# Will this change to a Trainium2 kernel pass its check?

The kernel runs 4 model parts in a row (aimv2, gmlpb, mamba370, rnnt) on the 8 cores of one Trainium2 chip. It is written with Tile and Bass and kept as a source tree under src/, which a build step joins into one file. The check builds it, runs it in the instruction-level simulator with the race detector on, and compares the outputs with a reference. The source before the change passes.

## The change

~~~diff
--- a/src/aimv2/dense.py
+++ b/src/aimv2/dense.py
@@ -74,10 +74,9 @@
         gelued = k.act.n
         for _ in range(2):
             turned = turn.copy(nc.vector, k.dve)
-        last = k.pe.n
         end = gate_up.later_out(k, 1, (k.bank[2], k.bank[4]), sums)
         finished(k, "wposT", turned)
-        finished(k, ["bank0", "bank1"], turned, (k.pe, last))
-        finished(k, "bank2", (k.dve, end), (k.pe, last))
-        finished(k, "bank3", (k.act, gelued), (k.pe, last))
+        finished(k, ["bank0", "bank1"], turned)
+        finished(k, "bank2", (k.dve, end))
+        finished(k, "bank3", (k.act, gelued))
 
--- a/src/aimv2/gate_up.py
+++ b/src/aimv2/gate_up.py
@@ -33,18 +33,22 @@
     _sums(k, pair, AHEAD[g], LAST, OWN, False)
 def later(k, g, pair):
     return _sums(k, pair, LATER[g], LAST, D)
+def _tokens(g, bank):
+    return bank[:, 0:D * LATER[g][1]].rearrange("p (i t) -> p i t", t=D)
+def later_tanh(k, g, bank, count):
+    k.pe.hold(k.nc.scalar, count)
+    k.dve.hold(k.nc.scalar)
+    return k.act(k.nc.scalar.activation(k["dth"][:, 0:LATER[g][1]], _tokens(g, bank), ACT.Tanh, scale=0.5))
+def later_mul(k, g, pair, count=0):
+    nc, (f0, cnt) = k.nc, LATER[g]
+    part = k["dpart"][:, 0:cnt]
+    k.dve(nc.vector.scalar_tensor_tensor(part, k["dth"][:, 0:cnt], 1.0, _tokens(g, pair[0]), ALU.add, ALU.mult))
+    k.pe.hold(nc.vector, count)
+    k.dve.hold(nc.vector)
+    return k.dve(nc.vector.scalar_tensor_tensor(k["hid"][:, f0:f0 + cnt, ABC:OWN], part, 0.5, _tokens(g, pair[1]), ALU.mult, ALU.mult))
 def later_out(k, g, pair, counts):
-    nc, (f0, cnt) = k.nc, LATER[g]
-    view = [p[:, 0:D * cnt].rearrange("p (i t) -> p i t", t=D) for p in pair]
-    th, part = k["dth"][:, 0:cnt], k["dpart"][:, 0:cnt]
-    k.pe.hold(nc.scalar, counts[0])
-    k.dve.hold(nc.scalar)
-    c = k.act(nc.scalar.activation(th, view[0], ACT.Tanh, scale=0.5))
-    k.act.hold(nc.vector, c)
-    k.dve(nc.vector.scalar_tensor_tensor(part, th, 1.0, view[0], ALU.add, ALU.mult))
-    k.pe.hold(nc.vector, counts[1])
-    k.dve.hold(nc.vector)
-    return k.dve(nc.vector.scalar_tensor_tensor(k["hid"][:, f0:f0 + cnt, ABC:OWN], part, 0.5, view[1], ALU.mult, ALU.mult))
+    k.act.hold(k.nc.vector, later_tanh(k, g, pair[0], counts[0]))
+    return later_mul(k, g, pair, counts[1])
 def gate_up(k, ready, behind):
     nc, act, dve, hid = k.nc, k.act, k.dve, k["hid"]
     banks = Ring([(k.bank[2 * i], k.bank[2 * i + 1]) for i in range(2)])
--- a/src/aimv2/plan.py
+++ b/src/aimv2/plan.py
@@ -41,7 +41,7 @@
     "sg1": (W + 40768, [128, 3, OWN], BF16),
     "x1p": (W + 39808, [ABC, 512], F32),
     "dth": (W + 15488, [128, 5, D], BF16),
-    "dpart": (W + 55968, [128, 5, D], F32),
+    "dpart": (W + 39808, [128, 5, D], F32),
     "xo_0": (W + 59136, [ABC, DIM], BF16),
     "xo_1": (W + 61184, [128, 512], BF16),
     "gm_0": (W + 62208, [ABC, DIM], BF16),
--- a/src/common/outputs.py
+++ b/src/common/outputs.py
@@ -29,13 +29,12 @@
     mark = k.nc.dram_tensor("mark", [1, 16], BF16)
     with k.tc.issue_after(k.nc.sync.dma_start(out=mark[:, :], in_=k["recv5_1"][0:1, 0, 0, 0:16]).ins):
         store(k, k.outs[1], y1[:])
-def late(k):
-    y0, = gather(k, ("y0_all", 768, 1024, _tokens(k["y0_0"], ABC)))
+def late(k, after):
+    with k.tc.issue_after(after.ins):
+        y0, y2, rest, y3 = gather(k, ("y0_all", 768, 1024, _tokens(k["y0_0"], ABC)), ("y2_all", 512, 1024, _tokens(k["y2"], AB)),
+                                  ("y0_rest", 512, 1024, _last(k["y0_1"])), ("y3_all", 480, 512, _halves(k["y3"])))
     store(k, k.outs[0][0:768, :], y0[:])
-    y2, = gather(k, ("y2_all", 512, 1024, _tokens(k["y2"], AB)))
     store(k, k.outs[2], y2[:])
-    rest, = gather(k, ("y0_rest", 512, 1024, _last(k["y0_1"])))
     store(k, k.outs[0][768:1280, :], rest[:])
-    y3, = gather(k, ("y3_all", 480, 512, _halves(k["y3"])))
     store(k, k.outs[3], y3[:], by=None)
 
--- a/src/gmlpb/dense_out.py
+++ b/src/gmlpb/dense_out.py
@@ -1,4 +1,5 @@
-from src.aimv2.down import first_part, release, rest_out, rest_sums
+from src.aimv2 import gate_up
+from src.aimv2.down import first_part, first_pieces, release, rest_out, rest_sums
 from src.common.dims import ABC, ALU, LN_EXP
 from src.common.pe import Feed, warm
 from src.common.section import behind, finished, section
@@ -21,23 +22,30 @@
                     dve.hold(nc.tensor, dve(nc.vector.tensor_tensor(prod[half, tiles], k["recv3_1"][half].rearrange("p (j i) t -> p i j t", i=2)[:, i], u[half, tiles], ALU.mult)))
             if g == 0:
                 dve.hold(nc.sync)
-                k.stream.issue("rback0")
+                k.stream.issue("down11")
             for t in range(4 * g, 4 * g + 4):
                 mm = nc.tensor.matmul(k.bank[5][0:ABC, :], prod[:, t, :], k[f"wout{t // 6}"][:, t % 6, :], start=False, stop=t == 11)
         c = pe(mm)
+        multiplied = gate_up.later_mul(k, 2, k.bank[0:2])
+        finished(k, "hid", (dve, multiplied))
         for h in range(2):
             k.stream.release(f"wout{h}", pe, c)
         pe.hold(nc.vector, c)
         added = dve(nc.vector.tensor_tensor(y[:], k.bank[5][0:ABC, :], k["y0_0"][:, 0:512], ALU.add))
         finished(k, "y1", (dve, added))
-        rest = Feed(rest_sums(k, k.bank[0], 0, 8))
-        rest.take(2)
+        first = Feed(first_pieces(k, 1, k.bank[7], 0, 16))
+        first.take(8)
         sent = norm_in(k, added, k.bank[6])
         finished(k, "send4", (dve, sent))
+        dve.hold(nc.tensor, multiplied)
         copied = turned(k, added, k.bank[1])
         finished(k, "y1T", (k.act, copied))
+        first.drain()
+        summed = pe.n
+        rest = Feed(rest_sums(k, k.bank[0], 0, 8))
+        rest.drain()
+        pe.hold(nc.vector, summed)
         first_part(k, k.bank[7])
-        rest.drain()
         summed = pe.n
         release(k, 0)
         last = warm(k, k.bank[4], 1, 64)
--- a/src/gmlpb/spatial.py
+++ b/src/gmlpb/spatial.py
@@ -1,5 +1,4 @@
 from src.aimv2 import gate_up
-from src.aimv2.down import first_sums
 from src.common.dims import ALU
 from src.common.section import behind, finished, section
 from src.gmlpb.config import parts
@@ -24,13 +23,11 @@
                 copied.append((k.dve, k.dve(nc.vector.scalar_tensor_tensor(k[f"send3_{q}"][:, 4 * th:4 * th + 4, :], out, k["ucols"][:, 12 + q:13 + q], off, ALU.mult, ALU.add))))
         for q in range(2):
             finished(k, f"send3_{q}", copied[2 * q + 1])
-        for b in range(4):
-            finished(k, f"bank{b}", (pe, pe.n), copied[b])
+        for b in range(2, 4):
+            finished(k, f"bank{b}", copied[b])
         behind(k)
         k.dve.hold(nc.vector)
         tap_diagonals(k)
-        sums = gate_up.later(k, 2, (k.bank[5], k.bank[6]))
-        gate_up.later_out(k, 2, (k.bank[5], k.bank[6]), sums)
-        last = first_sums(k, 1, k.bank[7], 0, 8)
-        finished(k, "bank7", (pe, last))
+        k.dve.hold(nc.tensor, copied[1][1])
+        gate_up.later_tanh(k, 2, k.bank[0], gate_up.later(k, 2, k.bank[0:2])[0])
 
--- a/src/mamba370/sequence.py
+++ b/src/mamba370/sequence.py
@@ -16,7 +16,7 @@
         p, mix, part = Project(k, s), Mix(k, s, bank[5:7]), Partial(k, s)
         in_order(k, s)
         s.need(nc.sync, "in4")
-        k.stream.issue("rup0")
+        k.stream.issue("rwo")
         rows = biases(k, k.io[0])
         p.dense("3", bank[1])
         steps.sizes(k, s, bank[7])
@@ -73,20 +73,18 @@
         link.values(k, s, bank[7])
         mix.near(2)
         mix.product(0)
-        s.need(nc.tensor, "behind")
-        tail = Feed(first_pieces(k, 1, bank[0], 8))
-        tail.take(2)
         mix.cut(3)
         mix.join(1)
         mix.far(2)
         mix.product(1)
-        tail.take(2)
         p.silu("z1")
         p.tanh("z0")
         mix.near(3)
         mix.join(2)
         mix.far(3)
         mix.product(2)
+        tail = Feed(first_pieces(k, 1, bank[0], 16))
+        s.need(nc.tensor, "behind")
         tail.take(3)
         p.silu("z0")
         mix.finish(0)
@@ -94,6 +92,7 @@
         for t in range(4):
             part.product(t, 0)
         tail.take(3)
+        summed = k.pe.n
         mix.join(3)
         mix.product(3)
         mix.finish(1)
@@ -108,6 +107,7 @@
         for t in range(4, 8):
             part.product(t, 0, 1)
             part.out(t, *(act if t % 2 else dve))
+        first_out(k, 1, bank[0], count=summed)
         finished(k, "pre", s.at["C0"])
         finished(k, "u", s.at["K1"])
         finished(k, [f"th{n}" for n in range(4)], s.at["Uz0"])
@@ -116,8 +116,6 @@
             finished(k, f"send5_{i}", *[s.at[f"O{t}"] for t in tiles], *([s.at["Q"]] if i == 1 else []))
         k.stream.release("mwo", *s.at["Y7"])
         behind(k)
-        tail.drain()
-        first_out(k, 1, bank[0])
         s.need(nc.tensor, "O3")
         warm(k, k.bank[7], 1)
 
--- a/src/rnnt/last.py
+++ b/src/rnnt/last.py
@@ -4,7 +4,7 @@
 from src.common.section import behind, finished, section
 from src.mamba370 import own
 from src.rnnt import drive, loop, mlp
-LOADS = {0: "rup1", 1: "rdn0", 3: "rdn1"}
+LOADS = {0: "rup0", 2: "rup1", 4: "rdn0", 6: "rdn1"}
 def last(k):
     nc = k.nc
     with section(k, "last"):
@@ -38,14 +38,14 @@
             if i == 8:
                 mlp.early(k, k.dve.n)
             if i == 9:
-                warm(k, k.bank[3], 2)
+                warm(k, k.bank[2], 2)
         def after(i):
             if i in (0, 4):
                 own.rows_out(k, at["rows"], k.bank[2], i // 4)
+            if i == 2:
+                at["second"] = own.add(k, scale, k.bank[3], at["sums"], "y2T1")
             if i == 7:
                 rest_out(k, k.bank[0], at["rest"], "y0_1")
-            if i == 2:
-                at["second"] = own.add(k, scale, k.bank[3], at["sums"], "y2T1")
         end = loop.loop(k, driven, first_n, between, after)
         nc.scalar.preload_act_table_set(LN_EXP)
         end = mlp.mlp(k, end)
--- a/src/rnnt/mlp.py
+++ b/src/rnnt/mlp.py
@@ -19,7 +19,7 @@
     nc, pe, act, dve = k.nc, k.pe, k.act, k.dve
     x, wide = _input(k), lambda t: t.unsqueeze(1).to_broadcast([128, 4, 64])
     bo = column(k, "rnnt_b_o", 4).unsqueeze(2).to_broadcast([128, 4, 64])
-    warm(k, k.bank[3], 1)
+    warm(k, k.bank[2], 1)
     pe.hold(nc.vector, c)
     c = dve(nc.vector.tensor_tensor(k["rxb"][:], x, bo, ALU.add))
     dve(nc.vector.tensor_tensor(k["x3"][:], x, bo, ALU.add))
@@ -27,7 +27,7 @@
     for j in range(4):
         last = nc.tensor.matmul(k.bank[1][:, 0:64], k["ones"][:], k["rxb"][:, j, :], start=j == 0, stop=j == 3)
     c = pe(last)
-    warm(k, k.bank[3], 3)
+    warm(k, k.bank[2], 3)
     pe.hold(nc.vector, c)
     dve.hold(nc.vector)
     c = dve(nc.vector.scalar_tensor_tensor(k["xc"][:], wide(k.bank[1][:, 0:64]), -1 / DIM, k["x3"][:], ALU.mult, ALU.add))
@@ -46,7 +46,7 @@
     for part in ("rxb", "xlo"):
         for j in range(4):
             _rows(k, j // 2, slice(128 * (j % 2), 128 * (j % 2) + 128), k[part][:, j, :], k["ident"][:], part == "rxb" and j % 2 == 0)
-    warm(k, k.bank[3], 2)
+    warm(k, k.bank[2], 2)
     dve.hold(nc.vector, gained)
     g, b = k["xg"], column(k, "rnnt_b_m", 4)
     dve(nc.vector.tensor_tensor(g[:], g[:], wide(k["xrs"][:]), ALU.mult))
--- a/src/schedule.py
+++ b/src/schedule.py
@@ -11,18 +11,17 @@
 from src.rnnt.last import last
 from src.rnnt import loads as rnnt_loads
 LOADS = [*gmlpb_loads.POSITION, *aimv2_loads.FIRST, *mamba_loads.W_IN, gmlpb_loads.W_OUT[0], *aimv2_loads.DOWN[0], *gmlpb_loads.W_IN,
-         gmlpb_loads.W_OUT[1], aimv2_loads.DOWN[1][0], *mamba_loads.W_OUT, rnnt_loads.GATES[2], *aimv2_loads.DOWN[1][1:], rnnt_loads.GATES[3],
-         *rnnt_loads.GATES[:2], *rnnt_loads.DENSE]
+         gmlpb_loads.W_OUT[1], *aimv2_loads.DOWN[1][:2], *mamba_loads.W_OUT, aimv2_loads.DOWN[1][2], *rnnt_loads.GATES[2:], *rnnt_loads.GATES[:2],
+         *rnnt_loads.DENSE]
 SLOT = [*range(14), 1,
         0, 2, 3,
         14,
         4, 5, 6,
         7, 0, 2,
-        8,
-        9, 13, 2,
-        10, 11, 12,
-        7, 14,
-        1, 8, 0, 3, 4]
+        8, 9, 10,
+        13, 11,
+        2, 12, 7, 14,
+        1, 8, 0, 3, 9]
 def run(k):
     attention(k)
     turn = "R e S t -> S e R t"
@@ -36,9 +35,12 @@
     arrived = k.nc.gpsimd.tensor_copy(k["ghalf"][0:1, 0:1], k["recv4"][0:1, 0, 0, 0:1])
     early = outputs.gather_early(k, arrived)
     sequence(k)
-    for h in range(2):
-        exchange.send(k, *[(k[f"recv5_{i}"][:], k[f"send5_{i}"][:], "R p S q l -> S p R q l") for i in range(2 * h, 2 * h + 2)])
+    part = lambda i: (k[f"recv5_{i}"][:], k[f"send5_{i}"][:], "R p S q l -> S p R q l")
+    exchange.send(k, part(0), part(1))
+    arrived = k.nc.gpsimd.tensor_copy(k["ghalf"][0:1, 1:2], k["recv5_1"][0:1, 0, 0, 0:1])
+    with k.tc.issue_after(arrived.ins):
+        exchange.send(k, part(2), part(3))
     outputs.store_early(k, *early)
     last(k)
-    outputs.late(k)
+    outputs.late(k, arrived)
 
~~~

## Review

The change moves dpart to W + 39808, splits later_out, reorders loads and slots, and merges late gathers. Which tiles in src/aimv2/plan.py lie at W + 39808 and beside it, and what offsets bound them?

~~~text
$ cat -n src/aimv2/plan.py | sed -n '1,80p'
1	from src.aimv2.config import DIM, T, TILES
2	from src.common.arena import CONST, EXTRA, RECV
3	from src.common.arena import WORK as W
4	from src.common.dims import ABC, BF16, D, F32, OWN
5	XN, PT = 4, 8
6	PLAN = {
7	    "hT": (W, [128, 8, T], BF16),
8	    "wqkv": (W + 20480, [128, 3, 8, 128], BF16),
9	    "qT": (W + 26624, [128, T], BF16),
10	    "kT": (W + 29184, [128, T], BF16),
11	    "v": (W + 31744, [128, 10, 132], BF16),
12	    "garows": (W + 34400, [128, 8], BF16),
13	    "ga": (W + 34400 + 256, [128, 8], F32),
14	    "stats1": (W + 34688, [128, 2, 16], F32),
15	    "junk": (W + 34816, [128, DIM], BF16),
16	    "squares": (W + 31744, [128, DIM], BF16),
17	    **{f"xn{i}": (W + 36864 + 2048 * i, [128, DIM], BF16) for i in range(XN)},
18	    **{f"xt{i}": (W + 45056 + 2048 * i, [128, DIM], BF16) for i in range(TILES)},
19	    **{f"pT{i}": (W + 38912 + 1024 * i, [128, 512], BF16) for i in range(PT)},
20	    "diag": (W + 47104, [128, 4, 128], BF16),
21	    "nmb0": (W + 48128, [128, 512], BF16),
22	    "nmb1": (W + 49152, [128, 512], BF16),
23	    "mixn": (W + 50176, [128, 4, 128], BF16),
24	    "send1a": (RECV + 14848, [128, 8, ABC], BF16),
25	    "send1b": (EXTRA + 6144, [128, 8, D], BF16),
26	    "mx": (CONST + 5216, [128, 10, 4], F32),
27	    "nm": (CONST + 5376, [128, 10], F32),
28	    "rinv": (CONST + 5440, [128, 12], F32),
29	    "recv1a": (RECV, [128, 8, ABC], BF16),
30	    "recv1b": (RECV + 1536, [128, 8, D], BF16),
31	    "x1_0": (W, [ABC, DIM], F32),
32	    "x1_1": (W + 4096, [128, 512], F32),
33	    "h2_0": (W + 6144, [ABC, DIM], BF16),
34	    "h2_1": (W + 8192, [128, 512], BF16),
35	    "h2T": (W + 9216, [128, 8, OWN], BF16),
36	    "y0_0": (W + 12352, [ABC, DIM], BF16),
37	    "y0_1": (W + 14400, [128, 512], BF16),
38	    "stats2": (W + 15424, [128, 16], F32),
39	    "hid": (W + 32768, [128, 22, OWN], BF16),
40	    "sg0": (W + 39808, [128, 3, OWN], BF16),
41	    "sg1": (W + 40768, [128, 3, OWN], BF16),
42	    "x1p": (W + 39808, [ABC, 512], F32),
43	    "dth": (W + 15488, [128, 5, D], BF16),
44	    "dpart": (W + 55968, [128, 5, D], F32),
45	    "xo_0": (W + 59136, [ABC, DIM], BF16),
46	    "xo_1": (W + 61184, [128, 512], BF16),
47	    "gm_0": (W + 62208, [ABC, DIM], BF16),
48	    "gm_1": (W + 64256, [128, 512], BF16),
49	}
~~~

The changed plan puts dpart, sg0 and x1p all at W + 39808, and hid below from W + 32768. The hazards are dpart against x1p and other work tiles, and the bank lifetimes. How does src/gmlpb/dense_out.py use banks 0, 1 and 7?

~~~text
$ cat -n src/gmlpb/dense_out.py | sed -n '1,60p'
1	from src.aimv2.down import first_part, release, rest_out, rest_sums
2	from src.common.dims import ABC, ALU, LN_EXP
3	from src.common.pe import Feed, warm
4	from src.common.section import behind, finished, section
5	from src.mamba370.own import norm_in, turned
6	def dense_out(k):
7	    nc, pe, dve = k.nc, k.pe, k.dve
8	    with section(k, "gmlpb_out"):
9	        nc.scalar.preload_act_table_set(LN_EXP)
10	        prod, y = k["prod"], k["y1"]
11	        u, row = k["uT"], slice(96, 97)
12	        k.stream.ready(nc.tensor, "wout0", "wout1")
13	        nc.tensor.matmul(k.bank[5][0:ABC, :], k["ones"][row, 0:ABC], k["brow"][row, 0:512], start=True, stop=False)
14	        for g in range(3):
15	            tiles = slice(4 * g, 4 * g + 4)
16	            if g < 2:
17	                dve.hold(nc.tensor, dve(nc.vector.tensor_tensor(prod[:, tiles], k["recv3_0"][:, tiles], u[:, tiles], ALU.mult)))
18	            else:
19	                for i in range(2):
20	                    half = slice(64 * i, 64 * i + 64)
21	                    dve.hold(nc.tensor, dve(nc.vector.tensor_tensor(prod[half, tiles], k["recv3_1"][half].rearrange("p (j i) t -> p i j t", i=2)[:, i], u[half, tiles], ALU.mult)))
22	            if g == 0:
23	                dve.hold(nc.sync)
24	                k.stream.issue("rback0")
25	            for t in range(4 * g, 4 * g + 4):
26	                mm = nc.tensor.matmul(k.bank[5][0:ABC, :], prod[:, t, :], k[f"wout{t // 6}"][:, t % 6, :], start=False, stop=t == 11)
27	        c = pe(mm)
28	        for h in range(2):
29	            k.stream.release(f"wout{h}", pe, c)
30	        pe.hold(nc.vector, c)
31	        added = dve(nc.vector.tensor_tensor(y[:], k.bank[5][0:ABC, :], k["y0_0"][:, 0:512], ALU.add))
32	        finished(k, "y1", (dve, added))
33	        rest = Feed(rest_sums(k, k.bank[0], 0, 8))
34	        rest.take(2)
35	        sent = norm_in(k, added, k.bank[6])
36	        finished(k, "send4", (dve, sent))
37	        copied = turned(k, added, k.bank[1])
38	        finished(k, "y1T", (k.act, copied))
39	        first_part(k, k.bank[7])
40	        rest.drain()
41	        summed = pe.n
42	        release(k, 0)
43	        last = warm(k, k.bank[4], 1, 64)
44	        k.pool(nc.gpsimd.memset(k["pre"][:, :, 0:4], 0.0))
45	        rest_out(k, k.bank[0], summed, "x1_1")
46	        finished(k, ["bank0", "bank1", "bank5", "bank6", "bank7"], (pe, summed), (dve, dve.n), (k.act, copied))
47	        finished(k, "bank4", (pe, last))
48	        behind(k)
~~~

What do first_pieces, first_part, rest_sums and release in src/aimv2/down.py read, write and wait for?

~~~text
$ cat -n src/aimv2/down.py | sed -n '1,80p'
1	from src.common.dims import ABC, ALU, D
2	from src.common.pe import Feed
3	from src.common.section import finished
4	TILES = 22
5	def first_pieces(k, n, bank, lo=0, hi=TILES, cols=slice(0, 512), late=(TILES, 0)):
6	    nc = k.nc
7	    for f in range(lo, hi):
8	        if f == late[0]:
9	            k.dve.hold(nc.tensor, late[1])
10	        k.stream.ready(nc.tensor, f"down{n}{f // 8}")
11	        last = nc.tensor.matmul(bank[0:ABC, cols], k["hid"][:, f, 0:ABC], k[f"down{n}{f // 8}"][:, f % 8, cols], start=f == lo, stop=f == hi - 1)
12	        if f == hi - 1:
13	            k.pe(last)
14	        yield
15	def first_sums(k, *args, **kwargs):
16	    Feed(first_pieces(k, *args, **kwargs)).drain()
17	    return k.pe.n
18	def first_part(k, bank):
19	    finished(k, ["x1_0", "x1p"], (k.dve, k.dve(k.nc.vector.tensor_tensor(k["x1p"][:], bank[0:ABC, :], k["x1_0"][:, 512:1024], ALU.add))))
20	def first_out(k, n, bank, cols=slice(0, 512), count=None):
21	    k.pe.hold(k.nc.vector, count)
22	    place = slice(512 * n + cols.start, 512 * n + cols.stop)
23	    x = k["x1p"][:, cols] if n else k["x1_0"][:, place]
24	    c = k.dve(k.nc.vector.tensor_tensor(k["y0_0"][:, place], bank[0:ABC, cols], x, ALU.add))
25	    finished(k, "y0_0", (k.dve, c))
26	    return c
27	def rest_sums(k, bank, lo, hi):
28	    nc = k.nc
29	    for f in range(lo, hi):
30	        for n in range(2):
31	            k.stream.ready(nc.tensor, f"down{n}{f // 8}")
32	            last = nc.tensor.matmul(bank[D * n:D * n + D, :], k["hid"][:, f, ABC:ABC + D], k[f"down{n}{f // 8}"][:, f % 8, :], start=f == lo, stop=f == hi - 1)
33	        if f == hi - 1:
34	            k.pe(last)
35	        if f % 2:
36	            yield
37	def release(k, *pieces):
38	    for j in pieces:
39	        for n in range(2):
40	            k.stream.release(f"down{n}{j}", k.pe, k.pe.n)
41	def rest_out(k, bank, count, name):
42	    k.pe.hold(k.nc.vector, count)
43	    finished(k, name, (k.dve, k.dve(k.nc.vector.tensor_tensor(k[name][:], bank[:], k["x1_1"][:], ALU.add))))
~~~

The pieces of down.py show that first_part reads bank 7 with no wait of its own. The finished call in first_part covers x1_0 and x1p together. Which waits stand on dpart, sg0, hid and the banks in src/aimv2/gate_up.py before the change?

~~~text
$ cat -n src/aimv2/gate_up.py | sed -n '1,80p'
1	from src.common.dims import ABC, ACT, ALU, D, OWN
2	from src.common.lanes import Ring
3	AHEAD = [(0, 3), (3, 3)]
4	WHOLE = [(6, 2)]
5	PART = [(8, 5), (13, 5), (18, 4)]
6	GROUPS = AHEAD + WHOLE + PART
7	LATER = [(8, 4), (12, 5), (17, 5)]
8	FIRST, LAST, ALL = (0, ABC), (ABC, D), (0, OWN)
9	def _weight(k, which, f):
10	    if f < 20:
11	        name = f"{('gate', 'up')[which]}{f // 4}"
12	        return name, k[name][:, :, 128 * (f % 4):128 * (f % 4) + 128]
13	    return "gu5", k["gu5"][:, which, :, 128 * (f - 20):128 * (f - 20) + 128]
14	def _sums(k, pair, tiles, tokens, width, free=True):
15	    (f0, cnt), (t0, n) = tiles, tokens
16	    for f in range(f0, f0 + cnt):
17	        counts = []
18	        for which in range(2):
19	            name, w = _weight(k, which, f)
20	            k.stream.ready(k.nc.tensor, name)
21	            at = width * (f - f0) + (t0 if width == OWN else 0)
22	            for kt in range(8):
23	                last = k.nc.tensor.matmul(pair[which][:, at:at + n], w[:, kt, :], k["h2T"][:, kt, t0:t0 + n], start=kt == 0, stop=kt == 7)
24	            if f == f0 + cnt - 1 or f % 4 == 3:
25	                counts.append(k.pe(last))
26	        if free and (f % 4 == 3 or f == 21):
27	            for m in ("gate", "up") if f < 20 else ():
28	                k.stream.release(f"{m}{f // 4}", k.pe, k.pe.n)
29	            if f == 21:
30	                k.stream.release("gu5", k.pe, k.pe.n)
31	    return counts
32	def ahead(k, g, pair):
33	    _sums(k, pair, AHEAD[g], LAST, OWN, False)
34	def later(k, g, pair):
35	    return _sums(k, pair, LATER[g], LAST, D)
36	def later_out(k, g, pair, counts):
37	    nc, (f0, cnt) = k.nc, LATER[g]
38	    view = [p[:, 0:D * cnt].rearrange("p (i t) -> p i t", t=D) for p in pair]
39	    th, part = k["dth"][:, 0:cnt], k["dpart"][:, 0:cnt]
40	    k.pe.hold(nc.scalar, counts[0])
41	    k.dve.hold(nc.scalar)
42	    c = k.act(nc.scalar.activation(th, view[0], ACT.Tanh, scale=0.5))
43	    k.act.hold(nc.vector, c)
44	    k.dve(nc.vector.scalar_tensor_tensor(part, th, 1.0, view[0], ALU.add, ALU.mult))
45	    k.pe.hold(nc.vector, counts[1])
46	    k.dve.hold(nc.vector)
47	    return k.dve(nc.vector.scalar_tensor_tensor(k["hid"][:, f0:f0 + cnt, ABC:OWN], part, 0.5, view[1], ALU.mult, ALU.mult))
48	def gate_up(k, ready, behind):
49	    nc, act, dve, hid = k.nc, k.act, k.dve, k["hid"]
50	    banks = Ring([(k.bank[2 * i], k.bank[2 * i + 1]) for i in range(2)])
51	    for lane, c in ready:
52	        lane.hold(nc.tensor, c)
53	    sg_read = {}
54	    for g, (f0, cnt) in enumerate(GROUPS):
55	        pair = banks.take(nc.tensor)
56	        tokens, width = (FIRST, OWN) if g < 2 else (ALL, OWN) if g < 3 else (FIRST, ABC)
57	        read = _sums(k, pair, (f0, cnt), tokens, width, g < 3)
58	        sg = k[f"sg{g % 2}"][:].rearrange("p i t -> p (i t)")[:, 0:width * cnt].rearrange("p (i t) -> p i t", t=width)
59	        view = [p[:, 0:width * cnt].rearrange("p (i t) -> p i t", t=width) for p in pair]
60	        k.pe.hold(nc.scalar, read[0])
61	        if g >= 2:
62	            dve.hold(nc.scalar, sg_read[g - 2])
63	        c = act(nc.scalar.activation(sg, view[0], ACT.Silu))
64	        act.hold(nc.vector, c)
65	        k.pe.hold(nc.vector, read[1])
66	        sg_read[g] = dve(nc.vector.tensor_tensor(hid[:, f0:f0 + cnt, 0:width], sg, view[1], ALU.mult))
67	        banks.give((act, c), (dve, sg_read[g]))
68	        behind(g)
69	    return [sg_read[g] for g in range(len(GROUPS))]
~~~

Which engines read banks 0 to 3 in src/gmlpb/spatial.py, and what does copied hold for each bank?

~~~text
$ cat -n src/gmlpb/spatial.py | sed -n '1,40p'
1	from src.aimv2 import gate_up
2	from src.aimv2.down import first_sums
3	from src.common.dims import ALU
4	from src.common.section import behind, finished, section
5	from src.gmlpb.config import parts
6	from src.mamba370.weights import tap_diagonals
7	def spatial(k):
8	    nc, pe = k.nc, k.pe
9	    with section(k, "gmlpb_spatial"):
10	        recv, wposT = k["recv2"], k["wposT"]
11	        copied, started = [], False
12	        for q in range(2):
13	            for th in range(2):
14	                ps = k.bank[2 * q + th]
15	                for c in range(8):
16	                    for rows, cols in parts(q):
17	                        mm = nc.tensor.matmul(ps[rows, 0:384], recv[:, c, cols], wposT[:, c, 384 * th:384 * th + 384], start=c == 0, stop=c == 7)
18	                    if not started:
19	                        started = True
20	                        pe.hold(nc.sync, pe(mm))
21	                        k.stream.issue("down10")
22	                pe.hold(nc.vector, pe(mm))
23	                out, off = (t.rearrange("p (c t) -> p c t", c=4) for t in (ps[:, 0:384], k["goff"][:, q, 384 * th:384 * th + 384]))
24	                copied.append((k.dve, k.dve(nc.vector.scalar_tensor_tensor(k[f"send3_{q}"][:, 4 * th:4 * th + 4, :], out, k["ucols"][:, 12 + q:13 + q], off, ALU.mult, ALU.add))))
25	        for q in range(2):
26	            finished(k, f"send3_{q}", copied[2 * q + 1])
27	        for b in range(4):
28	            finished(k, f"bank{b}", (pe, pe.n), copied[b])
29	        behind(k)
30	        k.dve.hold(nc.vector)
31	        tap_diagonals(k)
32	        sums = gate_up.later(k, 2, (k.bank[5], k.bank[6]))
33	        gate_up.later_out(k, 2, (k.bank[5], k.bank[6]), sums)
34	        last = first_sums(k, 1, k.bank[7], 0, 8)
35	        finished(k, "bank7", (pe, last))
~~~

Which calls in src/aimv2/dense.py access banks 0 to 3 last, and where are turned, end and gelued set?

~~~text
$ cat -n src/aimv2/dense.py | sed -n '1,80p'
1	from src.aimv2 import gate_up
2	from src.aimv2.down import first_out, first_sums
3	from src.aimv2.project import Own
4	from src.common import vectors
5	from src.common.dims import ACT, GELU, LN_EXP, SILU
6	from src.common.section import finished, section
7	from src.gmlpb import dense_in
8	from src.gmlpb.loads import constants
9	from src.gmlpb.position import Turn, pad
10	from src.mamba370 import weights
11	ISSUE = {0: "wout0", 1: "down01", 2: "win1", 4: "win2", 5: "win0"}
12	def dense(k):
13	    nc = k.nc
14	    with section(k, "aimv2_dense"):
15	        own, turn = Own(k), Turn(k)
16	        rows = constants(k, k.io[0])
17	        k.stream.issue("gu5")
18	        own.last_sums()
19	        own.sums(0)
20	        own.last_root()
21	        c = own.sums(1)
22	        k.pe.hold(nc.sync, c)
23	        k.stream.issue("wpg")
24	        ready = [own.last_turn(k.bank[6])]
25	        own.root()
26	        turn.tiles(k.bank[4:6], 0)
27	        for lane, c in ready:
28	            lane.hold(nc.tensor, c)
29	        gate_up.ahead(k, 0, (k.bank[0], k.bank[1]))
30	        ready += own.turn((k.bank[7], k.bank[6]))
31	        gate_up.ahead(k, 1, (k.bank[2], k.bank[3]))
32	        k.stream.take(nc.vector)
33	        nc.scalar.preload_act_table_set(SILU)
34	        for _ in range(2):
35	            copied = turn.copy(nc.scalar, k.act)
36	        def behind(g):
37	            if g == 0:
38	                vectors.turn(k, k.bank[6:8])
39	                pad(k, nc.vector, k.dve, "wposT")
40	            if g in ISSUE:
41	                k.stream.issue(ISSUE[g])
42	            if g == 1:
43	                weights.halves(k)
44	            if 2 <= g <= 4:
45	                weights.fold(k, g - 2)
46	        ready = gate_up.gate_up(k, ready, behind)
47	        nc.scalar.preload_act_table_set(LN_EXP)
48	        k.act(nc.scalar.activation(k["hf"][:], k["hdt"][:, 1, :], ACT.Exp))
49	        copied[0].hold(nc.tensor, copied[1])
50	        k.dve.hold(nc.tensor, ready[-2])
51	        pieces = [(k.bank[0], slice(0, 384)), (k.bank[4], slice(384, 512))]
52	        counts = [first_sums(k, 0, bank, cols=cols, late=(gate_up.GROUPS[-1][0], ready[-1])) for bank, cols in pieces]
53	        sums = gate_up.later(k, 0, (k.bank[1], k.bank[2]))
54	        ready = dense_in.norm_in(k, [(lambda i=i, p=p: first_out(k, 0, *p, counts[i]), p[1]) for i, p in enumerate(pieces)], k.bank[4])
55	        k.stream.issue("wout1")
56	        nc.scalar.preload_act_table_set(GELU)
57	        left = gate_up.later_out(k, 0, (k.bank[1], k.bank[2]), sums)
58	        k.io[0].hold(nc.tensor, rows)
59	        k.io[0].hold(nc.vector, rows)
60	        done = dense_in.second_half(k, ready, [k.bank[b] for b in (0, 4, 1)], left)
61	        nc.scalar.preload_act_table_set(LN_EXP)
62	        c = dense_in.norm_second(k, done)
63	        ready = dense_in.rstd_second(k, c)
64	        send = dense_in.scale_second(k, ready)
65	        finished(k, "gvn", (k.dve, send))
66	        nc.scalar.preload_act_table_set(GELU)
67	        banks = [k.bank[b] for b in (3, 6, 7)]
68	        k.act.hold(nc.tensor, done[0])
69	        counts = dense_in.first_half(k, banks)
70	        k.act.hold(nc.tensor, done[2])
71	        turn.tiles(k.bank[0:2], 2)
72	        sums = gate_up.later(k, 1, (k.bank[2], k.bank[4]))
73	        dense_in.gelu_first(k, counts, banks)
74	        gelued = k.act.n
75	        for _ in range(2):
76	            turned = turn.copy(nc.vector, k.dve)
77	        last = k.pe.n
78	        end = gate_up.later_out(k, 1, (k.bank[2], k.bank[4]), sums)
79	        finished(k, "wposT", turned)
80	        finished(k, ["bank0", "bank1"], turned, (k.pe, last))
~~~

The dpart tile moved to W + 39808. Which other plans place a tile between W + 38000 and W + 43999, and so could share its bytes?

~~~text
$ grep -rnE 'W(ORK)? \+ (3[2-9]|4[0-3])[0-9]{3}\b' src
src/aimv2/plan.py:12:    "garows": (W + 34400, [128, 8], BF16),
src/aimv2/plan.py:13:    "ga": (W + 34400 + 256, [128, 8], F32),
src/aimv2/plan.py:14:    "stats1": (W + 34688, [128, 2, 16], F32),
src/aimv2/plan.py:15:    "junk": (W + 34816, [128, DIM], BF16),
src/aimv2/plan.py:17:    **{f"xn{i}": (W + 36864 + 2048 * i, [128, DIM], BF16) for i in range(XN)},
src/aimv2/plan.py:19:    **{f"pT{i}": (W + 38912 + 1024 * i, [128, 512], BF16) for i in range(PT)},
src/aimv2/plan.py:39:    "hid": (W + 32768, [128, 22, OWN], BF16),
src/aimv2/plan.py:40:    "sg0": (W + 39808, [128, 3, OWN], BF16),
src/aimv2/plan.py:41:    "sg1": (W + 40768, [128, 3, OWN], BF16),
src/aimv2/plan.py:42:    "x1p": (W + 39808, [ABC, 512], F32),
src/gmlpb/plan.py:10:    "goff": (W + 41728, [128, 2, T], F32),
src/mamba370/plan.py:6:    "dtap": (W + 41856, [128, 16, 128], BF16),
~~~

The grep showed goff from W + 41728 and dtap from W + 41856, above dpart; x1p and sg0 share its start. Which tiles lie at W + 15000 to W + 16999, where dth must now live into dense_out?

~~~text
$ grep -rnE 'def place|def __getitem__|W(ORK)? \+ (1[2-6])[0-9]{3}\b' src
src/aimv2/plan.py:36:    "y0_0": (W + 12352, [ABC, DIM], BF16),
src/aimv2/plan.py:37:    "y0_1": (W + 14400, [128, 512], BF16),
src/aimv2/plan.py:38:    "stats2": (W + 15424, [128, 16], F32),
src/aimv2/plan.py:43:    "dth": (W + 15488, [128, 5, D], BF16),
src/aimv2/attend.py:66:    def place(self, b):
src/common/kit.py:7:    def __getitem__(self, b):
src/common/kit.py:26:    def place(self, name, offset, shape, dtype=BF16):
src/common/kit.py:31:    def __getitem__(self, name):
src/common/arena.py:18:    def place(self, name, offset, shape, dtype=BF16):
src/gmlpb/plan.py:5:WPP = [W + 12352, W + 13888, W + 16640, W + 18176, *(EXTRA + 1536 * i for i in range(4))]
src/gmlpb/plan.py:8:    "y1": (W + 15552, [ABC, DIM], BF16),
src/mamba370/plan.py:8:    "hn": (W + 16896, [AB, 512], BF16),
src/mamba370/plan.py:26:    "fd1": (W + 16896, [128, 1280], BF16),
src/build.py:181:    def place(name):
~~~

The grep showed y1 at W + 15552, [ABC, DIM], in src/gmlpb/plan.py, starting inside the 640 bytes that dth fills from W + 15488; dense_out names y1 at its line 10. In dense_out, later_mul reads dth before y1 is written, both by nc.vector. What do lines 76 to 130 of src/mamba370/sequence.py set for the out of bank 0?

~~~text
$ cat -n src/mamba370/sequence.py | sed -n '76,130p'
76	        s.need(nc.tensor, "behind")
77	        tail = Feed(first_pieces(k, 1, bank[0], 8))
78	        tail.take(2)
79	        mix.cut(3)
80	        mix.join(1)
81	        mix.far(2)
82	        mix.product(1)
83	        tail.take(2)
84	        p.silu("z1")
85	        p.tanh("z0")
86	        mix.near(3)
87	        mix.join(2)
88	        mix.far(3)
89	        mix.product(2)
90	        tail.take(3)
91	        p.silu("z0")
92	        mix.finish(0)
93	        part.square(0)
94	        for t in range(4):
95	            part.product(t, 0)
96	        tail.take(3)
97	        mix.join(3)
98	        mix.product(3)
99	        mix.finish(1)
100	        part.square(1)
101	        for t in range(4):
102	            part.product(t, 1)
103	        part.out(0, *dve)
104	        part.out(1, *act)
105	        part.squares()
106	        part.out(2, *dve)
107	        part.out(3, *act)
108	        for t in range(4, 8):
109	            part.product(t, 0, 1)
110	            part.out(t, *(act if t % 2 else dve))
111	        finished(k, "pre", s.at["C0"])
112	        finished(k, "u", s.at["K1"])
113	        finished(k, [f"th{n}" for n in range(4)], s.at["Uz0"])
114	        finished(k, "bmd", (k.io[0], rows))
115	        for i, tiles in enumerate(PIECES):
116	            finished(k, f"send5_{i}", *[s.at[f"O{t}"] for t in tiles], *([s.at["Q"]] if i == 1 else []))
117	        k.stream.release("mwo", *s.at["Y7"])
118	        behind(k)
119	        tail.drain()
120	        first_out(k, 1, bank[0])
121	        s.need(nc.tensor, "O3")
122	        warm(k, k.bank[7], 1)
~~~

Which waits precede each issue in src/rnnt/last.py, and where do banks 0, 2 and 3 get written and read?

~~~text
$ cat -n src/rnnt/last.py | sed -n '1,70p'
1	from src.aimv2.down import release, rest_out, rest_sums
2	from src.common.dims import LN_EXP, SIGMOID
3	from src.common.pe import Feed, warm
4	from src.common.section import behind, finished, section
5	from src.mamba370 import own
6	from src.rnnt import drive, loop, mlp
7	LOADS = {0: "rup1", 1: "rdn0", 3: "rdn1"}
8	def last(k):
9	    nc = k.nc
10	    with section(k, "last"):
11	        nc.scalar.preload_act_table_set(LN_EXP)
12	        drive.bias_columns(k)
13	        state = loop.first(k, k.bank[5])
14	        drive.biases(k, state)
15	        first_n = loop.early(k, state)
16	        padded = k.pool(nc.gpsimd.memset(k["trC"][:], 0.0))
17	        own.add_up(k, 0, k.bank[2])
18	        scale = own.scale(k, k.bank[3])
19	        summed = own.add_up(k, 1, k.bank[2])
20	        nc.scalar.preload_act_table_set(SIGMOID)
21	        ready = own.add(k, scale, k.bank[2], summed, "y2T0")
22	        driven = drive.drive(k, ready)
23	        k.pool.hold(nc.vector, padded)
24	        at, rest = {}, Feed(rest_sums(k, k.bank[0], 8, 22))
25	        def between(i):
26	            if i in LOADS:
27	                k.pe.hold(nc.sync)
28	                k.stream.issue(LOADS[i])
29	            if i in (0, 4):
30	                at["rows"] = own.rows(k, at.get("second", ready), k.bank[2], f"y2T{i // 4}")
31	            if i in (1, 2):
32	                at["sums"] = own.add_up(k, i + 1, k.bank[3])
33	            if i:
34	                rest.take(1)
35	            if i == 7:
36	                at["rest"] = k.pe.n
37	                release(k, 1, 2)
38	            if i == 8:
39	                mlp.early(k, k.dve.n)
40	            if i == 9:
41	                warm(k, k.bank[3], 2)
42	        def after(i):
43	            if i in (0, 4):
44	                own.rows_out(k, at["rows"], k.bank[2], i // 4)
45	            if i == 7:
46	                rest_out(k, k.bank[0], at["rest"], "y0_1")
47	            if i == 2:
48	                at["second"] = own.add(k, scale, k.bank[3], at["sums"], "y2T1")
49	        end = loop.loop(k, driven, first_n, between, after)
50	        nc.scalar.preload_act_table_set(LN_EXP)
51	        end = mlp.mlp(k, end)
52	        finished(k, "y3", (k.dve, end))
53	        behind(k)
~~~

The warm bank moves from 3 to 2. Which banks does src/rnnt/mlp.py read and write between its warm calls?

~~~text
$ cat -n src/rnnt/mlp.py | sed -n '1,80p'
1	from src.common.dims import ACT, ALU, SEQ, STEPS
2	from src.common.pe import mm, warm
3	from src.common.norms import rstd
4	from src.common.vectors import column
5	from src.rnnt.config import DIM, EARLY
6	def _input(k):
7	    return k.bank[7][:, 0:256].rearrange("p (j t) -> p j t", j=4)
8	def _trail(k, lo, hi, last):
9	    for j in range(4):
10	        for kt in range(4):
11	            out = mm(k, _input(k)[:, j, lo:hi], k["rwo"][:, kt, 128 * j:128 * j + 128], k["trC"][:, kt, lo:hi], False, last and kt == 3)
12	    return k.pe(out)
13	def early(k, ready):
14	    k.dve.hold(k.nc.tensor, ready)
15	    k.stream.ready(k.nc.tensor, "rwo")
16	    mm(k, _input(k), k["ident"][:], k["y2T0"][:], True)
17	    _trail(k, 0, EARLY, False)
18	def norm(k, c):
19	    nc, pe, act, dve = k.nc, k.pe, k.act, k.dve
20	    x, wide = _input(k), lambda t: t.unsqueeze(1).to_broadcast([128, 4, 64])
21	    bo = column(k, "rnnt_b_o", 4).unsqueeze(2).to_broadcast([128, 4, 64])
22	    warm(k, k.bank[3], 1)
23	    pe.hold(nc.vector, c)
24	    c = dve(nc.vector.tensor_tensor(k["rxb"][:], x, bo, ALU.add))
25	    dve(nc.vector.tensor_tensor(k["x3"][:], x, bo, ALU.add))
26	    dve.hold(nc.tensor, c)
27	    for j in range(4):
28	        last = nc.tensor.matmul(k.bank[1][:, 0:64], k["ones"][:], k["rxb"][:, j, :], start=j == 0, stop=j == 3)
29	    c = pe(last)
30	    warm(k, k.bank[3], 3)
31	    pe.hold(nc.vector, c)
32	    dve.hold(nc.vector)
33	    c = dve(nc.vector.scalar_tensor_tensor(k["xc"][:], wide(k.bank[1][:, 0:64]), -1 / DIM, k["x3"][:], ALU.mult, ALU.add))
34	    dve.hold(nc.scalar, c)
35	    squared = act(nc.scalar.activation(k["xsq"][:], k["xc"][:], ACT.Square))
36	    low = dve(nc.vector.tensor_tensor(k["xlo"][:], k["x3"][:], k["rxb"][:], ALU.subtract))
37	    dve.hold(nc.vector, c)
38	    for j in range(4):
39	        gained = dve(nc.vector.tensor_scalar(k["xg"][:, j], k["xc"][:, j], column(k, "rnnt_g_m", 4)[:, j:j + 1], None, ALU.mult))
40	    act.hold(nc.tensor, squared)
41	    for j in range(4):
42	        last = nc.tensor.matmul(k.bank[0][:, 0:64], k["ones"][:], k["xsq"][:, j, :], start=j == 0, stop=j == 3)
43	    c = pe(last)
44	    act.hold(nc.vector, rstd(k, k["xrs"][:], k.bank[0][:, 0:64], [(pe, c)], 1 / DIM))
45	    dve.hold(nc.tensor, low)
46	    for part in ("rxb", "xlo"):
47	        for j in range(4):
48	            _rows(k, j // 2, slice(128 * (j % 2), 128 * (j % 2) + 128), k[part][:, j, :], k["ident"][:], part == "rxb" and j % 2 == 0)
49	    warm(k, k.bank[3], 2)
50	    dve.hold(nc.vector, gained)
51	    g, b = k["xg"], column(k, "rnnt_b_m", 4)
52	    dve(nc.vector.tensor_tensor(g[:], g[:], wide(k["xrs"][:]), ALU.mult))
53	    dve.hold(nc.vector)
54	    for j in range(4):
55	        c = dve(nc.vector.tensor_scalar(k["rhT"][:, j], g[:, j], b[:, j:j + 1], None, ALU.add))
56	    return c
57	def up(k, ready):
58	    nc, pe, act, dve, bias = k.nc, k.pe, k.act, k.dve, column(k, "rnnt_b_mup", 16)
59	    k.stream.ready(nc.tensor, "rup0", "rup1", "rdn0", "rdn1")
60	    done = []
61	    for g in range(4):
62	        bank = k.bank[2 + g]
63	        for i in range(4):
64	            f = 4 * g + i
65	            for kt in range(4):
66	                dve.hold(nc.tensor, ready - 3 + kt)
67	                last = nc.tensor.matmul(bank[:, 64 * i:64 * i + 64], k[f"rup{f // 8}"][:, kt, 128 * (f % 8):128 * (f % 8) + 128], k["rhT"][:, kt], start=kt == 0, stop=kt == 3)
68	        c = pe(last)
69	        out = k["rhid"][:, 4 * g:4 * g + 4, :]
70	        if g % 2:
71	            pe.hold(nc.vector, c)
72	            dve.hold(nc.vector)
73	            dve(nc.vector.tensor_tensor(k["rtmp"][:], bank[:, 0:256].rearrange("p (i t) -> p i t", i=4), bias[:, 4 * g:4 * g + 4].unsqueeze(2).to_broadcast([128, 4, 64]), ALU.add))
74	            dve.hold(nc.vector)
75	            done.append((dve, dve(nc.vector.tensor_scalar(out, k["rtmp"][:], 0.0, None, ALU.max))))
76	        else:
77	            pe.hold(nc.scalar, c)
78	            for i in range(4):
79	                last = nc.scalar.activation(out[:, i], bank[:, 64 * i:64 * i + 64], ACT.Relu, bias=bias[:, 4 * g + i:4 * g + i + 1])
80	            done.append((act, act(last)))
~~~

Bank 2 also carries the rows of own.py at steps 0 and 4. Which lines of src/mamba370/own.py hold an engine, name a lane or read a bank, and which engine runs rows_out?

~~~text
$ grep -rnE 'def |hold|bank|nc\.|k\.(pe|act|dve)|return' src/mamba370/own.py
6:def norm_in(k, ready, bank):
7:    nc, dve, act, y, st = k.nc, k.dve, k.act, k["y1"], k["mstats"]
8:    dve.hold(nc.vector, ready)
9:    c = dve(nc.vector.scalar_tensor_tensor(k["mjunk"][:], y[0:AB, :], 1 / 512, y[0:AB, :], ALU.mult, ALU.mult, accum_out=st[0:AB, 0:1]))
10:    act.hold(nc.vector, rstd(k, st[0:AB, 1:2], st[0:AB, 0:1], [(dve, c)]))
11:    c = dve(nc.vector.tensor_scalar(k["hn"][:], y[0:AB, :], st[0:AB, 1:2], None, ALU.mult))
12:    dve.hold(nc.tensor, c)
13:    view, c = flip(k, bank, k["hn"][:], AB, 4)
14:    return flip_out(k, k["send4"][:], view, c)
15:def turned(k, ready, bank):
16:    k.dve.hold(k.nc.tensor, ready)
17:    view, c = flip(k, bank, k["y1"][0:AB, :], AB, 4)
18:    k.pe.hold(k.nc.scalar, c)
19:    return k.act(k.nc.scalar.copy(k["y1T"][:], view))
20:def scale(k, bank):
22:        last = mm(k, bank[:, 0:AB], k["ones"][:], k["recv5_1"][:, c, 2, :], c == 0, c == CORES - 1)
23:    return rstd(k, k["mrs"][:], bank[:, 0:AB], [(k.pe, k.pe(last))], 1 / INNER)
24:def add_up(k, piece, bank):
25:    out = _tiles(bank)[:, 2 * (piece % 2):2 * (piece % 2) + 2]
28:    return k.pe(last)
29:def _tiles(bank):
30:    return bank[:, 0:4 * AB].rearrange("p (t a) -> p t a", t=4)
31:def add(k, scale, bank, count, name):
32:    nc, dve, part = k.nc, k.dve, k["mpart"]
33:    k.act.hold(nc.vector, scale)
34:    k.pe.hold(nc.vector, count)
35:    dve(nc.vector.tensor_tensor(part[:], _tiles(bank), k["mrs"][:].unsqueeze(1).to_broadcast([128, 4, AB]), ALU.mult))
36:    dve.hold(nc.vector)
37:    return dve(nc.vector.tensor_tensor(k[name][:], part[:], k["y1T"][:], ALU.add))
38:def rows(k, ready, bank, name):
39:    k.dve.hold(k.nc.tensor, ready)
40:    ps = bank[:].bitcast(BF16)
42:        last = k.nc.tensor.transpose(ps[0:AB, 128 * t:128 * t + 128], k[name][:, t, :], k["ident"][:])
43:    return k.pe(last)
44:def rows_out(k, count, bank, half):
45:    k.pe.hold(k.nc.vector, count)
46:    finished(k, "y2", (k.dve, k.dve(k.nc.vector.tensor_copy(k["y2"][:, 512 * half:512 * half + 512], bank[:].bitcast(BF16)[0:AB, 0:512]))))
~~~

In last.py, mlp.early at step 8 holds nc.tensor on the current DVE count, which follows rows_out(4) on nc.vector, before the warm on bank 2. The body of _rows was not shown. No hazard among those worked through has come out as firing. Does the changed kernel build, run clean and match the reference?

## Verdict

1. The change splits later_out into later_tanh and later_mul, moves dpart and loads, carries 16 tiles of down in bank 7 and merges the late gathers.
2. dpart fills 5*64*4 = 1280 bytes from W + 39808 (the numeric D is likely 64), below goff at W + 41728. In dense, sg0 and sg1 precede it: later_tanh holds nc.scalar on DVE, then later_out holds nc.vector on ACT. In dense_out, x1p is written after multiplied, bank 7's drain and pe.hold.
3. The overlap that weighs most is dth at W + 15488 with y1 at W + 15552. y1 is named first but written after later_mul reads dth, both on nc.vector; the second multiply waits for the first. How the simulator treats the earlier naming was not read; likely harmless.
4. In dense_out, norm_in holds nc.tensor on a DVE count later than multiplied, which guards banks 0 and 1 before turned and rest_sums; the hold on multiplied comes after it. In spatial, copied[1] guards them before later.
5. Six takes finish f = 16 to 21, so summed covers bank 0.
6. mlp.early holds PE on DVE after rows_out(4), before warm on bank 2; up restarts bank 2, so _rows likely lies elsewhere.
7. The lowering of issue_after was not read and stays open; a cycle looks unlikely.

Forecast: passes.

## The check

~~~text
tile_stack_aimv2_gmlpb_mamba370_rnnt.py: 52 modules, 2214 lines
Relative error of output 0 in the simulator: 3.362e-03
Relative error of output 1 in the simulator: 5.265e-03
Relative error of output 2 in the simulator: 7.131e-03
Relative error of output 3 in the simulator: 8.382e-03
1 passed
~~~

## What the pass rests on

The check passed, with the largest relative error 8.382e-03 on output 3. The later sums of spatial.py now overwrite banks 0 and 1, which nc.vector reads into send3_0, and one added hold on nc.tensor stands between. Does the race detector object when that hold alone is taken away?

In src/gmlpb/spatial.py the hold of nc.tensor on copied[1][1] makes PE wait until nc.vector has read banks 0 and 1 into send3_0, before gate_up.later(k, 2, ...) writes those banks. In the lines read, _sums holds PE on stream arrivals alone. The pe.hold on nc.vector orders the other direction. Without the hold, the matmuls into bank 0 or bank 1 are unordered with the DVE reads, and the race detector should stop the run with RaceCondition.

~~~diff
--- a/src/gmlpb/spatial.py
+++ b/src/gmlpb/spatial.py
@@ -28,6 +28,5 @@
         behind(k)
         k.dve.hold(nc.vector)
         tap_diagonals(k)
-        k.dve.hold(nc.tensor, copied[1][1])
         gate_up.later_tanh(k, 2, k.bank[0], gate_up.later(k, 2, k.bank[0:2])[0])
 
~~~

The build should succeed and the run should stop on bank 0 or bank 1, likely between a PE matmul of _sums in gate_up.py line 23 and the DVE read in spatial.py.

~~~text
tile_stack_aimv2_gmlpb_mamba370_rnnt.py: 52 modules, 2213 lines
E   concourse.bass_interp.WorkerRaceCondition: Worker process crashed during simulation: 1 (exit code 1), 2 (exit code 1), 3 (exit code 1), 4 (exit code 1), 5 (exit code 1), 6 (exit code 1), 8 (exit code 1)
E   Worker 1 raised bass_rust.PsumBankConflict: PSUM bank conflict (core 0): PE WRITE(bank0) and the earlier DVE READ(bank0) both use PSUM bank 0, partitions 0-31, and nothing orders them: the earlier instruction is DVE instruction #157 and engine PE is only synchronized with DVE instructions through #156. Two engines may not access one 2048-byte PSUM bank within the same 32-partition quadrant at the same time, reads included and whether or not their bytes overlap (here partitions 0-127 on DVE and 0-127 on PE): the bank is one single-ported RAM per partition and the hardware does not arbitrate. On trn2 the NEFF runs to completion and NRT reports TRAINIUM_NC_ERROR_TYPE_PSUM_COLLISION (NRT_EXEC_COMPLETED_WITH_ERR, code 1004), a colliding read can return corrupted data and a colliding Activation or DVE write is mostly dropped; measured for every pairing of a PE write, an Activation read or write and a DVE read or write in one block, clean across quadrants and across banks. Order the two with a semaphore wait, or put them on different banks. (neuron-cc's scheduler fences such pairs, in a
E   Prior Instruction I-2433 : DVE TensorScalarPtr wait:S[DMAHOSTGEN0_88]>=16 out=[dt.bfloat16@timed_kernel/send3_0_2432_set:[[768, 128], [1, 384]]] in=[dt.float32@bank0_set:[[512, 128], [1, 384]], dt.float32@timed_kernel/ucols_1582_set+12:[[14, 128], [1, 1]], dt.float32@timed_kernel/goff_1228_set:[[1536, 128], [1, 384]]] op0=AluOpType.mult reverse0=False op1=AluOpType.add reverse1=False apply_transpose=False is_tensor_scalar_addr=False is_scalar_tensor_tensor=True is_tensor_tensor_scan=False negate_second_output=False  update:S[dve]++1 layer=timed_kernel
E   Current Instruction I-2504 :  PE Matmult out=[dt.float32@bank0_set:[[512, 128], [1, 64]]] in=[dt.bfloat16@timed_kernel/h2T_1377_set+96:[[1280, 128], [1, 64]], dt.bfloat16@timed_kernel/gate4_170_set+128:[[4096, 128], [1, 128]]] start_tensor_calc=True stop_tensor_calc=False tile_size=(128, 128) tile_position=(0, 0)  layer=timed_kernel
E   Prior READ AP: PhysicalAccessPattern(ap=[[512, 128], [1, 384]], offset=0, dtype=dt.float32, dynamic_ap_info=None, memref='bank0', memsetref='bank0_set', shape_register=None, bass_ap=None)
E   Current WRITE AP: PhysicalAccessPattern(ap=[[512, 128], [1, 64]], offset=0, dtype=dt.float32, dynamic_ap_info=None, memref='bank0', memsetref='bank0_set', shape_register=None, bass_ap=None)
E   Prior Instruction Traceback:
E     File "test_sim_stack_aimv2_gmlpb_mamba370_rnnt.py", line 1161, in test_tile_stack_aimv2_gmlpb_mamba370_rnnt
E       _rtest()
E     File "test_sim_stack_aimv2_gmlpb_mamba370_rnnt.py", line 867, in test_tile_stack_aimv2_gmlpb_mamba370_rnnt
E       _ret = tile_stack_aimv2_gmlpb_mamba370_rnnt_kernel(tc, ins, outs)
E     File "src/main.py:28, in tile_stack_aimv2_gmlpb_mamba370_rnnt_kernel
E       schedule__run(k)
E     File "src/schedule.py:31, in schedule__run
E       gmlpb_spatial__spatial(k)
E     File "src/gmlpb/spatial.py:23, in gmlpb_spatial__spatial
E       copied.append((k.dve, k.dve(nc.vector.scalar_tensor_tensor(k[f"send3_{q}"][:, 4 * th:4 * th + 4, :], out, k["ucols"][:, 12 + q:13 + q], off, common_dims__ALU.mult, common_dims__ALU.add))))
E   Current Instruction Traceback:
E     File "test_sim_stack_aimv2_gmlpb_mamba370_rnnt.py", line 1161, in test_tile_stack_aimv2_gmlpb_mamba370_rnnt
E       _rtest()
E     File "test_sim_stack_aimv2_gmlpb_mamba370_rnnt.py", line 867, in test_tile_stack_aimv2_gmlpb_mamba370_rnnt
E       _ret = tile_stack_aimv2_gmlpb_mamba370_rnnt_kernel(tc, ins, outs)
E     File "src/main.py:28, in tile_stack_aimv2_gmlpb_mamba370_rnnt_kernel
E       schedule__run(k)
E     File "src/schedule.py:31, in schedule__run
E       gmlpb_spatial__spatial(k)
E     File "src/gmlpb/spatial.py:31, in gmlpb_spatial__spatial
E       aimv2_gate_up__later_tanh(k, 2, k.bank[0], aimv2_gate_up__later(k, 2, k.bank[0:2])[0])
E     File "src/aimv2/gate_up.py:35, in aimv2_gate_up__later
E       return aimv2_gate_up___sums(k, pair, aimv2_gate_up__LATER[g], aimv2_gate_up__LAST, common_dims__D)
E     File "src/aimv2/gate_up.py:23, in aimv2_gate_up___sums
E       last = k.nc.tensor.matmul(pair[which][:, at:at + n], w[:, kt, :], k["h2T"][:, kt, t0:t0 + n], start=kt == 0, stop=kt == 7)
E   (The other workers' errors are in this exception's `raised`, and on stderr.)
1 failed
~~~

## Why

In src/gmlpb/spatial.py the change moves the later sums from banks 5 and 6 to banks 0 and 1, which nc.vector reads into send3_0. Before those sums, nc.tensor waits on the dve semaphore for copied[1][1]. The changed kernel passed. With that hold alone removed, the run stopped with PsumBankConflict: a PE write to bank 0 that nothing ordered after the DVE read of bank 0, instruction #157; PE was synchronized with DVE only through #156. The runs do not isolate the placement of dth and dpart, the load order or the merged gathers.

In these versions, the check passed with spatial's later sums in banks its copies did not read, or in banks 0 and 1 with PE waiting for those reads, and failed in banks 0 and 1 without that wait.

Read before the verdict: src/aimv2/plan.py:1-80, src/gmlpb/dense_out.py:1-60, src/aimv2/down.py:1-80, src/aimv2/gate_up.py:1-80, src/gmlpb/spatial.py:1-40, src/aimv2/dense.py:1-80, src/mamba370/sequence.py:76-130, src/rnnt/last.py:1-70, src/rnnt/mlp.py:1-80.
